# Will this change to a Trainium2 kernel pass its check?

The kernel runs 3 model parts in a row (ditxl, bertb, codegen350) on the 8 cores of one Trainium2 chip. It is written with Tile and Bass and kept as a source tree under src/, which a build step joins into one file. The check builds it, runs it in the instruction-level simulator with the race detector on, and compares the outputs with a reference. The source before the change passes.

## The change

~~~diff
--- a/src/bertb/heads.py
+++ b/src/bertb/heads.py
@@ -4,17 +4,19 @@
 from src.ditxl.config import NT as N
 BASE = dict(pe=4 * N + 4, max=2 * N, row=4, exp=2 * N, pv=2, mix=4)
 O_BANKS = (6, 7)
-def run(k, between, *fillers):
+def run(k, between, hooks):
     t, s, pe = k.t, k.s, k.pe
     a = attn.Heads(c.NT, c.E, c.AUG, c.SCALE, qkv.BANKS, O_BANKS, (t.b_qT0, t.b_qT1), (t.b_kT0, t.b_kT1), t.b_vA, t.b_pT, t.b_nmax, t.b_rec, t.b_mix, BASE)
+    hooks[("q",)]()
     pe.wait_ge(s.bq_act, 2)
     pe.wait_ge(s.bq_dve, 2)
     for i in range(c.NT):
         if i == 2:
             qkv.turn_v(k)
+            hooks[("v",)]()
             pe.wait_ge(s.bq_act, 4)
         attn.s_tile(k, a, 0, i), attn.maximum(k, a, 0, i)
     between()
     attn.row(k, a, 0, 0)
-    attn.second_half(k, a, *fillers)
+    attn.second_half(k, a, hooks)
 
--- a/src/bertb/load.py
+++ b/src/bertb/load.py
@@ -1,16 +1,16 @@
-from src.common.stream import cut, issue, issue_by_rank
+from src.common.stream import issue, issue_by_rank, parts
 from src.bertb import config as c
 ROW_DMAS = 10
 def rows(k):
-    t, sp = k.t, k.sp
-    sp.wait_ge(k.s.su_pool, 9)
+    t, pool = k.t, k.pool
+    pool.wait_ge(k.s.su_pool, 9)
     for at, name, n in (
         (c.B_V, "bertb_b_v", 6), (c.B_O, "bertb_b_o", 6), (c.G_A, "bertb_g_a", 6), (c.B_A, "bertb_b_a", 6), (c.B_DOWN, "bertb_b_down", 6),
         (c.G_M, "bertb_g_m", 6), (c.B_M, "bertb_b_m", 6), (c.C_GA, "codegen350_g_a", 8), (c.C_BA, "codegen350_b_a", 8),
         (c.C_UP, "codegen350_b_up", 4),
     ):
-        sp.dma_start(t.b_rows[at : at + n, :], k.ins[name].rearrange("(n p) -> n p", p=128)).then_inc(k.s.rows_b, 16)
-    sp.dma_start(t.b_up[:], k.ins["bertb_b_up"].rearrange("(n p) -> n p", p=128)).then_inc(k.s.rows_u, 16)
+        pool.dma_start(t.b_rows[at : at + n, :], k.ins[name].rearrange("(n p) -> n p", p=128)).then_inc(k.s.rows_b, 16)
+    pool.dma_start(t.b_up[:], k.ins["bertb_b_up"].rearrange("(n p) -> n p", p=128)).then_inc(k.s.rows_u, 16)
 def first(k):
     t, g = k.t, lambda n: k.ins["bertb_" + n]
     def mine(rank):
@@ -18,9 +18,9 @@
         small = [(t.b_rows[i : i + 2, :64], g("b_" + n)[at].rearrange("(h e) -> h e", e=64)) for i, n in ((c.B_Q, "q"), (c.B_K, "k"))]
         return small + [(t.b_wqkv[:, i], g("w_" + n)[:, at].rearrange("(k p) n -> p k n", p=128)) for i, n in enumerate("qkv")]
     issue_by_rank(k, "b_wqkv", 5, mine)
-    issue(k, "b_wo", *cut(t.b_wo, g("w_o").rearrange("(k p) n -> p k n", p=128)))
+    issue(k, "b_wo", *parts(t.b_wo, g("w_o").rearrange("(k p) n -> p k n", p=128), 3))
 def up(k):
-    issue(k, "b_wup", *cut(k.t.b_wup, k.ins["bertb_w_up"].rearrange("(k p) n -> p k n", p=128)))
+    issue(k, "b_wup", *parts(k.t.b_wup, k.ins["bertb_w_up"].rearrange("(k p) n -> p k n", p=128), 1))
 def down(k):
-    issue(k, "b_wdn", *cut(k.t.b_wdn, k.ins["bertb_w_down"].rearrange("(k p) n -> p k n", p=128)))
+    issue(k, "b_wdn", *parts(k.t.b_wdn, k.ins["bertb_w_down"].rearrange("(k p) n -> p k n", p=128), 2))
 
--- a/src/bertb/oproj.py
+++ b/src/bertb/oproj.py
@@ -11,7 +11,7 @@
     dve.tensor_tensor(t.b_xb[:], t.d_y[:, 0, : c.KC, :], t.b_cols[:, c.B_O : c.B_O + 6].unsqueeze(2).to_broadcast([128, c.KC, c.L]), ALU.add).then_inc(s.bo_dve, 1)
 def send_mix(k, at_mix):
     k.pool.wait_ge(k.s.at_mix, at_mix)
-    exchange.scatter(k, k.t.b_mr[:], k.t.b_mix[:], k.s.x_bmix, "R (S b) i f -> S (i b) R f")
+    exchange.scatter(k, k.t.b_mr[:], k.t.b_mix[:], k.s.x_bmix, "R (S b) i f -> S (i b) R f", k.s.sent_bmix)
 def project(k):
     t, s, pe, dve = k.t, k.s, k.pe, k.dve
     ps = k.bank(TURN, dt=BF)[:, : c.KC * c.L].rearrange("p (f l) -> p f l", l=c.L)
--- a/src/bertb/qkv.py
+++ b/src/bertb/qkv.py
@@ -26,7 +26,7 @@
     t, s = k.t, k.s
     f = slice(3 * p, 3 * p + 3)
     k.pool.wait_ge(s.rd_dve, 1 + 3 * p + 3)
-    exchange.gather(k, t.b_xa[:, :, f, :], t.d_y[:, 0, f, :], (s.x_hand0, s.x_hand1)[p], "R p k l -> S p R k l")
+    exchange.gather(k, t.b_xa[:, :, f, :], t.d_y[:, 0, f, :], (s.x_hand0, s.x_hand1)[p], "R p k l -> S p R k l", s.sent_hand)
 def products(k):
     t, s, pe = k.t, k.s, k.pe
     pe.wait_ge(s.dn_dve, 9)
--- a/src/codegen350/ff.py
+++ b/src/codegen350/ff.py
@@ -44,11 +44,13 @@
     act.copy(t.c_part[:, :512], k.bank(SHARE[0])[: c.B, :]).then_inc(s.cf_act, 1)
     dve.wait_ge(s.cf_pe, 3)
     dve.tensor_copy(t.c_part[:, 512:], k.bank(SHARE[1])[: c.B, :]).then_inc(s.cf_dve, 1)
-def finish(k):
-    t, s, pe, dve, pool = k.t, k.s, k.pe, k.dve, k.pool
+def send_share(k):
+    t, s, pool = k.t, k.s, k.pool
     pool.wait_ge(s.cf_act, 5)
     pool.wait_ge(s.cf_dve, 1)
     exchange.scatter(k, t.c_pr[:], t.c_part[:], s.x_part, "R t (S f) -> S t R f")
+def finish(k):
+    t, s, pe, dve, pool = k.t, k.s, k.pe, k.dve, k.pool
     ps = k.bank(SUM)[: c.B, :128]
     pe.wait_ge(s.x_part, exchange.RECV)
     for r in range(8):
--- a/src/codegen350/keys.py
+++ b/src/codegen350/keys.py
@@ -9,8 +9,8 @@
     v, i = tile(k, b)
     return v[:, i, :]
 ORDER = (6, 7, 8, 9, 10, 11, 0, 1, 2, 3, 4, 5)
-def turn(k, r, bank):
-    s, pe, engine = k.s, k.pe, (k.act, k.dve)[r % 2]
+def up(k, r, bank):
+    s, pe = k.s, k.pe
     first = c.GROUP * ORDER[r]
     v, i = tile(k, first)
     if i == 0:
@@ -19,6 +19,10 @@
     for b in range(c.GROUP):
         last = pe.transpose(ps[:, 128 * b : 128 * b + 128], v[:, i + b, :], k.t.ident[:])
     last.then_inc(s.ck_pe, 1)
+def back(k, r, bank):
+    s, engine = k.s, (k.act, k.dve)[r % 2]
+    v, i = tile(k, c.GROUP * ORDER[r])
+    ps = k.bank(bank, dt=BF)
     engine.wait_ge(s.ck_pe, r + 1)
     out, src = v[:, i : i + c.GROUP, :], ps.rearrange("p (b n) -> p b n", n=128)
     if engine is k.act:
@@ -27,7 +31,7 @@
         engine.tensor_copy(out, src).then_inc(s.ck_dve, 1)
 def turns(k, first, banks):
     for i, bank in enumerate(banks):
-        turn(k, first + i, bank)
+        up(k, first + i, bank), back(k, first + i, bank)
 def turned(k, engine, n):
     engine.wait_ge(k.s.ck_act, (n + 1) // 2)
     engine.wait_ge(k.s.ck_dve, n // 2)
--- a/src/codegen350/load.py
+++ b/src/codegen350/load.py
@@ -1,15 +1,15 @@
-from src.common.stream import cut, issue
+from src.common.stream import issue, parts
 from src.codegen350 import config as c
 def rows(k):
-    t, sp, g = k.t, k.sp, lambda n: k.ins["codegen350_" + n]
+    t, g = k.t, lambda n: k.ins["codegen350_" + n]
     for dst, src in ((t.c_cs[:, 0, :], g("cos")[:, :]), (t.c_cs[:, 1, :], g("sin")[:, :]), (t.c_bdn[:], g("b_down").rearrange("(a d) -> a d", a=1))):
-        sp.dma_start(dst, src).then_inc(k.s.rows_c, 16)
+        k.pool.dma_start(dst, src).then_inc(k.s.rows_c, 16)
 def piece(k, name, i, tile):
     src = k.ins["codegen350_" + name][c.PIECE * i : c.PIECE * (i + 1)]
     return tile[:], src.rearrange("b h (p two) e -> (h p) b (two e)", two=2)
 def keys(k, i):
     issue(k, f"c_k{i}", piece(k, "k_past", i, (k.t.c_k0, k.t.c_k1, k.t.c_k2, k.t.c_k3)[i]))
-COUNTS = {"late_q": 48, "late_u": 32, "late_f": 16 * (4 + 8), "late_v": 64}
+COUNTS = {"late_q": 48, "late_u": 32, "late_f": 16 * (2 + 2), "late_v": 64}
 def late(k, sem, dmas):
     for dst, src in dmas:
         k.sp.dma_start(dst, src).then_inc(sem, 16)
@@ -17,11 +17,11 @@
     late(k, k.s.late_q, [(k.t.c_wqkv[:, i], k.ins["codegen350_w_" + n].rearrange("(k p) n -> p k n", p=128)) for i, n in enumerate("qkv")])
 def ff(k, i):
     dst, name = ((k.t.c_wup, "w_up"), (k.t.c_wdn, "w_down"))[i]
-    late(k, (k.s.late_u, k.s.late_f)[i], cut(dst, k.ins["codegen350_" + name].rearrange("(k p) n -> p k n", p=128)))
+    late(k, (k.s.late_u, k.s.late_f)[i], parts(dst, k.ins["codegen350_" + name].rearrange("(k p) n -> p k n", p=128), dst.shape[1] // 2))
 def values(k, i):
     late(k, k.s.late_v, [piece(k, "v_past", i, (k.t.c_v0, k.t.c_v1, k.t.c_v2, k.t.c_v3)[i])])
 def out(k):
     src = k.ins["codegen350_w_o"].rearrange("(h e) n -> e h n", h=2)
     for i in range(2):
-        late(k, k.s.late_f, cut(k.t.c_wo[64 * i : 64 * i + 64], src))
+        late(k, k.s.late_f, [(k.t.c_wo[64 * i : 64 * i + 64], src)])
 
--- a/src/codegen350/qkv.py
+++ b/src/codegen350/qkv.py
@@ -7,7 +7,7 @@
 STATS = (0, 4)
 def hand_over(k):
     k.pool.wait_ge(k.s.bd_dve, 11)
-    exchange.gather(k, k.t.c_ya[:], k.t.b_y[:], k.s.x_hand_c, "R p k l -> S p R k l")
+    exchange.gather(k, k.t.c_ya[:], k.t.b_y[:], k.s.x_hand_c, "R p k l -> S p R k l", k.s.sent_hc)
 def ln(k):
     t, s = k.t, k.s
     base = {"pe": 0, "dve": 1, "act": -1}
@@ -20,10 +20,12 @@
     k.pe.wait_ge(s.cl_dve, 2)
     mean_pe(k, m, 1), center(k, m, 1)
 def ln_end(k):
-    t, s, m = k.t, k.s, ln(k)
+    t, m = k.t, ln(k)
     variance(k, m, 1), scaled(k, m, 1)
     affine(k, m, 1, t.c_hT[:], t.b_cols[:, 46:54], t.b_cols[:, 54:62], [j % c.XC for j in range(c.KC)])
-    k.dve.tensor_scalar(t.c_xm[:], t.c_x[:], t.c_first[:], None, ALU.mult).then_inc(s.cl_dve, 1)
+def own(k):
+    t = k.t
+    k.dve.tensor_scalar(t.c_xm[:], t.c_x[:], t.c_first[:], None, ALU.mult).then_inc(k.s.cl_dve, 1)
 def products(k):
     t, s, pe, dve, act = k.t, k.s, k.pe, k.dve, k.act
     for i, n in enumerate("qkv"):
--- a/src/codegen350/rot.py
+++ b/src/codegen350/rot.py
@@ -12,8 +12,8 @@
         (t.c_hrow[:, 0, 64:128], 0.0), (t.c_hrow[:, 1, 0:64], 0.0),
     ):
         dve.memset(out, value).then_inc(s.cr_dve, 1)
-def rotation(k, bank):
-    t, s, dve, pe = k.t, k.s, k.dve, k.pe
+def rows(k):
+    t, s, dve = k.t, k.s, k.dve
     dve.wait_ge(s.rows_c, 48)
     dve.wait_ge(s.cr_dve, 10)
     for h in range(2):
@@ -21,6 +21,8 @@
             at = slice(64 * h + odd, 64 * h + 32, 2)
             dve.tensor_copy(t.c_row[:, 0, at], t.c_cs[:, 0, :]).then_inc(s.cr_dve, 1)
             dve.tensor_scalar(t.c_row[:, 1, at], t.c_cs[:, 1, :], -1.0 if odd else 1.0, None, ALU.mult).then_inc(s.cr_dve, 1)
+def rotation(k, bank):
+    t, s, dve, pe = k.t, k.s, k.dve, k.pe
     pe.wait_ge(s.cr_dve, 18)
     ps = k.bank(bank)[:, 0:2]
     for i in range(2):
--- a/src/codegen350/scores.py
+++ b/src/codegen350/scores.py
@@ -31,6 +31,8 @@
     dve.reduce_max(t.c_nm[:], tp.rearrange("b r (h n) -> b h r n", h=2), axis=AX.XY, negate=True).then_inc(s.cs_dve, 1)
     dve.wait_ge(s.cs_dve, 3)
     dve.scalar_tensor_tensor(t.c_nmax[:], own, -1.0, t.c_nm[:], ALU.mult, ALU.min).then_inc(s.cs_dve, 1)
+def row(k):
+    t, s, pe, dve = k.t, k.s, k.pe, k.dve
     row = k.bank(ROW)[0:1, : 2 * c.B].rearrange("p (h b) -> p h b", h=2)
     pe.wait_ge(s.cs_dve, 4)
     for h in range(2):
--- a/src/common/attn.py
+++ b/src/common/attn.py
@@ -96,8 +96,9 @@
     dve.reciprocal(a.rec[:], o[:, :, a.e : a.e + 1]).then_inc(s.at_mix, 1)
     dve.wait_ge(s.at_mix, a.b["mix"] + 2 * h + 1)
     dve.tensor_mul(a.mix[:, :, a.e * h : a.e * h + a.e], o[:, :, : a.e], a.rec[:].to_broadcast([128, n, a.e])).then_inc(s.at_mix, 1)
-def second_half(k, a, first=None, second=None, third=None):
+def second_half(k, a, hooks):
     n = a.n
+    at = lambda *p: p in hooks and hooks[p]()
     row(k, a, 0, 1)
     empty_row(k, a, 0, 1, k.act)
     for i in range(n):
@@ -105,22 +106,20 @@
         maximum(k, a, 1, i)
         t_tile(k, a, 0, i)
         exp(k, a, 0, i)
-        if i == 0 and first:
-            first()
-        if i == 2 and second:
-            second()
+        at("T0", i)
         if i:
             pv(k, a, 0, i - 1)
-    if third:
-        third()
+    at("row1")
     row(k, a, 1, 0)
     empty_row(k, a, 1, 0, k.dve)
     pv(k, a, 0, n - 1)
     row(k, a, 1, 1)
     empty_row(k, a, 1, 1, k.dve)
+    at("row")
     for i in range(n):
         t_tile(k, a, 1, i)
         exp(k, a, 1, i)
+        at("T1", i)
         if i:
             pv(k, a, 1, i - 1)
         else:
--- a/src/common/exchange.py
+++ b/src/common/exchange.py
@@ -2,6 +2,10 @@
 RECV = 16
 SENT = 16
 TO0 = 4
+LAST = {"sent": 3, "sent_m1": 1, "sent_mix": 2, "sent_h2": 3, "sent_h2b": 3, "sent_hand": 2, "sent_bmix": 1, "sent_hc": 1, "sent_ff": 6, "sent_pair": 2}
+def all_sent(k, engine):
+    for name, n in LAST.items():
+        engine.wait_ge(getattr(k.s, name), n * SENT)
 def gather(k, every, mine, sem, pattern, sent=None):
     k.pool.remote_dma_broadcast_einops(every, mine, sem, sent or k.s.sent, repeat=pattern)
 def scatter(k, every, mine, sem, pattern, sent=None):
--- a/src/common/kernel.py
+++ b/src/common/kernel.py
@@ -13,7 +13,7 @@
         self.t = place_all(nc, plan)
         self.psum = psum
         self.ring = [getattr(self.s, n) for n in STREAM]
-        self.counts, self.landed = [0] * len(STREAM), {}
+        self.issued, self.counts, self.landed = 0, [0] * len(STREAM), {}
     def bank(self, b, n=1, dt=F32):
         v = self.psum[:, b * BANK : (b + n) * BANK]
         return v if dt == F32 else v.bitcast(dt)
--- a/src/common/sems.py
+++ b/src/common/sems.py
@@ -1,6 +1,6 @@
 from src.common.stream import NAMES as STREAM
 COMMON = (
-    "su_pool su_fix enda got0 end1 got1 end end2 late_q late_u late_f late_v sent sent_h2 sent_ff sent_pair sent0 own0 sent1 "
+    "su_pool su_fix enda got0 end1 got1 end end2 late_q late_u late_f late_v sent sent_m1 sent_mix sent_h2 sent_h2b sent_hand sent_bmix sent_hc sent_ff sent_pair sent0 own0 sent1 "
     "own1 sent2 own2 at_pe at_max at_row at_exp at_pv at_mix"
 ).split()
 DITXL = (
--- a/src/common/stream.py
+++ b/src/common/stream.py
@@ -1,26 +1,30 @@
-RING = 8
+RING = 3
 NAMES = [f"stream{i}" for i in range(RING)]
-PIECE = 256
-def cut(dst, src, n=PIECE):
-    return [(dst[:, :, a : a + n], src[:, :, a : a + n]) for a in range(0, dst.shape[2], n)]
-def begin(k, name, dmas):
-    i = len(k.landed)
-    sem, count = k.ring[i % RING], k.counts[i % RING]
-    if count:
-        k.sp.wait_ge(sem, count)
-    k.counts[i % RING] = count + 16 * dmas
-    k.landed[name] = sem, count + 16 * dmas
-    return sem
+def parts(dst, src, n):
+    return [(dst[:, a : min(a + n, dst.shape[1])], src[:, a : min(a + n, dst.shape[1])]) for a in range(0, dst.shape[1], n)]
+def slot(k, marks, wait=True):
+    i = k.issued % RING
+    if wait and k.counts[i]:
+        k.sp.wait_ge(k.ring[i], k.counts[i])
+    k.counts[i] += 16
+    k.issued += 1
+    marks[i] = k.counts[i]
+    return k.ring[i]
 def issue(k, name, *dmas):
-    sem = begin(k, name, len(dmas))
+    marks = k.landed[name] = {}
     for dst, src in dmas:
+        sem = slot(k, marks)
         k.sp.dma_start(dst, src).then_inc(sem, 16)
 def issue_by_rank(k, name, count, dmas_of):
-    sem = begin(k, name, count)
+    marks = k.landed[name] = {}
+    for i in range(RING):
+        k.sp.wait_ge(k.ring[i], k.counts[i])
+    sems = [slot(k, marks, False) for _ in range(count)]
     for arm in k.sp.switch_core_id(n=128):
-        for dst, src in dmas_of(arm.logical % 8):
+        for sem, (dst, src) in zip(sems, dmas_of(arm.logical % 8), strict=True):
             k.sp.dma_start(dst, src).then_inc(sem, 16)
 def landed(k, engine, *names):
     for n in names:
-        engine.wait_ge(*k.landed[n])
+        for i, count in k.landed[n].items():
+            engine.wait_ge(k.ring[i], count)
 
--- a/src/ditxl/down.py
+++ b/src/ditxl/down.py
@@ -3,7 +3,7 @@
 from src.common.stream import landed
 from src.ditxl import config as c
 BANKS = ((0, 4, 5), (2, 3, 1))
-SUM_BANKS = ((6, 7, 6), (1, 2, 1))
+SUM_BANKS = ((6, 7, 6), (3, 6, 7))
 def down(k, u, first, last_chunk):
     t, s, pe, dve = k.t, k.s, k.pe, k.dve
     if first == 0:
@@ -39,8 +39,8 @@
         pe.wait_ge(s.up_act, 5)
     else:
         pe.wait_ge(s.dn_dve, 18)
-    if p == 2:
-        pe.wait_ge(s.rd_dve, 10 * u + 4)
+    if p == 2 and u == 0:
+        pe.wait_ge(s.rd_dve, 4)
     for r in range(8):
         mm = pe.matmul(ps, t.ident[:], (t.d_pr0, t.d_pr1)[u][:, r, f, :], start=r == 0, stop=r == 7)
     mm.then_inc(s.rd_pe, 1)
--- a/src/ditxl/heads.py
+++ b/src/ditxl/heads.py
@@ -30,6 +30,6 @@
     pe.wait_ge(s.qv_act, 2)
     mod.second_sums(k, bank)
     attn.second_half(
-        k, a, lambda: mod.second_rest(k, bank), lambda: (columns.second_biases(k), mod.second_rows(k, bank)),
-        lambda: pe.wait_ge(s.md_dve, 9))
+        k, a, {("T0", 0): lambda: mod.second_rest(k, bank), ("T0", 2): lambda: (columns.second_biases(k), mod.second_rows(k, bank)),
+               ("row1",): lambda: pe.wait_ge(s.md_dve, 9)})
 
--- a/src/ditxl/load.py
+++ b/src/ditxl/load.py
@@ -1,4 +1,5 @@
-from src.common.stream import cut, issue, issue_by_rank, landed
+from src.common import exchange
+from src.common.stream import issue, issue_by_rank, landed, parts
 from src.ditxl import config as c
 def early(k):
     t, act, g = k.t, k.act, lambda n: k.ins["ditxl_" + n]
@@ -12,7 +13,7 @@
     k.act.dma_start(t.d_wqkv[:, 0], g("w_q")).then_inc(k.s.w_q, 16)
 def late_rows(k):
     g = k.ins["ditxl_w_v"].rearrange("(k p) n -> p k n", p=128)
-    k.pool.wait_ge(k.s.x_m1, 16)
+    k.pool.wait_ge(k.s.sent_m1, exchange.SENT)
     k.pool.dma_start(k.t.d_wqkv[:, 2], g).then_inc(k.s.w_v, 16)
 def rows(k):
     t, sp, g = k.t, k.sp, lambda n: k.ins["ditxl_" + n]
@@ -37,19 +38,19 @@
     issue(k, "d_wm1b", (t.d_wm1b[:], wm[128:144, :one]))
     for j in range(2, c.NT):
         tile(j)
-    k.sp.wait_ge(k.s.x_m1, 16)
+    k.sp.wait_ge(k.s.sent_m1, exchange.SENT)
     issue(k, "d_wk", (t.d_wqkv[:, 1], g("w_k").rearrange("(k p) n -> p k n", p=128)))
 def second(k):
     t, g = k.t, lambda n: k.ins["ditxl_" + n]
     kp = lambda w: w.rearrange("(k p) n -> p k n", p=128)
     wm, one, wdn = g("w_mod"), 128 * c.M1, kp(g("w_down")[0:512, :])
     xr = g("x").rearrange("(h r l) d -> r h l d", h=2, r=8)
-    issue(k, "d_wo", *cut(t.d_wo, kp(g("w_o")), 288))
+    issue(k, "d_wo", *parts(t.d_wo, kp(g("w_o")), 2))
     rows(k)
     k.sp.wait_ge(k.s.md_h, 6)
     k.sp.wait_ge(k.s.md_ha, 3)
     issue(k, "d_wm2", (t.d_wm2[:], wm[0:128, one:]), (t.d_wm2b[:], wm[128:144, one:]))
     issue_by_rank(k, "d_xo", 2, lambda r: [(t.d_xo[c.L * h : c.L * (h + 1), :], xr[r, h]) for h in range(2)])
-    issue(k, "d_wup", *cut(t.d_wup, kp(g("w_up")), 288))
-    issue(k, "d_wdn", *cut(t.d_wdn[:, :4, :], wdn, 288), (t.d_wdn[:64, 4, :], g("w_down")[512:576, :]))
+    issue(k, "d_wup", *parts(t.d_wup, kp(g("w_up")), 3))
+    issue(k, "d_wdn", *parts(t.d_wdn[:, :4, :], wdn, 2), (t.d_wdn[:64, 4, :], g("w_down")[512:576, :]))
 
--- a/src/ditxl/mod.py
+++ b/src/ditxl/mod.py
@@ -54,7 +54,7 @@
     sums(k, ps, t.d_wm1, range(c.M1), "d_wm1")
     rest(k, ps, t.d_wm1b, c.M1, "d_wm1b", t.d_m1, 1)
     rows(k, ps, c.M1, t.d_m1, t.d_m1r, 1, 3)
-    exchange.gather(k, t.d_m1a[:], t.d_m1r[:], k.s.x_m1, "R b f -> S b R f")
+    exchange.gather(k, t.d_m1a[:], t.d_m1r[:], k.s.x_m1, "R b f -> S b R f", k.s.sent_m1)
 def first_total(k, bank):
     total(k, bank, c.M1, k.t.d_m1a, k.s.x_m1, 3)
 def first_columns(k, bank):
--- a/src/ditxl/oproj.py
+++ b/src/ditxl/oproj.py
@@ -10,7 +10,7 @@
     t, s = k.t, k.s
     k.pool.wait_ge(s.at_mix, 4)
     for u, h in enumerate(c.HALVES):
-        exchange.scatter(k, t.d_mr[:, u], t.d_mix[64 * h : 64 * h + 64], (s.x_mix0, s.x_mix1)[u], "R (S a) j f -> S (a j) R f")
+        exchange.scatter(k, t.d_mr[:, u], t.d_mix[64 * h : 64 * h + 64], (s.x_mix0, s.x_mix1)[u], "R (S a) j f -> S (a j) R f", s.sent_mix)
 def sems(k, u):
     s = k.s
     return ((s.op0_pe, s.op0_dve, s.op0_act), (s.op1_pe, s.op1_dve, s.op1_act))[u]
@@ -63,5 +63,5 @@
         if p and u == 0:
             k.pool.wait_ge(s.sent_h2, exchange.SENT * p)
         f = slice(3 * p, 3 * p + 3)
-        exchange.gather(k, (t.d_h2a0, t.d_h2a1)[u][:, :, f, :], t.d_h2[:, u, f, :], getattr(s, f"x_h2_{u}{p}"), "R p k l -> S p R k l", sent=s.sent_h2)
+        exchange.gather(k, (t.d_h2a0, t.d_h2a1)[u][:, :, f, :], t.d_h2[:, u, f, :], getattr(s, f"x_h2_{u}{p}"), "R p k l -> S p R k l", (s.sent_h2, s.sent_h2b)[u])
 
--- a/src/plan.py
+++ b/src/plan.py
@@ -44,9 +44,8 @@
 LOADED = {"late_f": {"c_wdn", "c_wo"}, "late_v": {"c_v0", "c_v1", "c_v2", "c_v3"}}
 LATE = LOADED["late_f"] | LOADED["late_v"]
 NEW = {"c_nmax", "c_mrow", "c_ps", "c_dd", "c_u", "c_mix", "c_part"}
-SUM = {"c_part", "c_pr", "c_blk", "c_y", "ident"}
-NOT_FIRST = {"c_sb", "c_hid"}
-FIRST = {n for n, *_ in PLAN} - LATE - NEW - NOT_FIRST - SUM | {"ident"}
-SCORES = NOT_FIRST | {"c_k0", "c_k1", "c_k2", "c_k3", "c_qbd", "c_hT", "c_wup", "c_nm", "b_cols", "ident", "d_pr1", "d_mod", "d_r", "d_y", "d_out"}
-SECOND = NEW | LATE | {"c_sb", "c_nm", "c_p", "c_xm", "c_z", "c_v", "c_hid", "c_hrow", "c_fr", "c_bdn", "ones", "ident"}
+SUM = {"c_pr", "c_blk", "c_y", "ident"}
+FIRST = {n for n, *_ in PLAN} - LATE - NEW - SUM | {"ident"}
+SECOND = NEW | LATE | {"c_sb", "c_nm", "c_p", "c_xm", "c_z", "c_v", "c_hid", "c_hrow", "c_fr", "c_bdn", "c_pr", "ones", "ident"}
+SECOND |= {"d_wdn", "d_hid", "d_part", "d_pr1", "d_mod", "d_r", "d_y", "d_out"}
 
--- a/src/schedule.py
+++ b/src/schedule.py
@@ -1,14 +1,16 @@
 from concourse import mybir
 from src.bertb import ff, qkv as bqkv
 from src.bertb import heads as bheads
+from src.bertb import load as bload
 from src.bertb import oproj as boproj
 from src.bertb import out as bout
 from src.codegen350 import ff as cff
 from src.codegen350 import keys, rot, scores
 from src.codegen350 import qkv as cqkv
 from src import stream_order as stream
+from src.codegen350 import load as gload
 from src.codegen350.load import COUNTS
-from src.plan import FIRST, LOADED, SCORES, SECOND, SUM
+from src.plan import FIRST, LOADED, SECOND, SUM
 from src.common import exchange, setup
 from src.common.warm import warm
 from src.ditxl import columns, down, heads, ln1, load, mod, oproj, out, own, qkv, up
@@ -18,7 +20,7 @@
     load.short_rows(k)
     columns.first_biases(k, 6)
     mod.first(k, 7)
-    load.late_rows(k)
+    load.late_rows(k), bload.rows(k), gload.rows(k)
 def start(k):
     k.act.preload_act_table_set("exp_and_others")
     setup.constants(k)
@@ -41,8 +43,11 @@
     oproj.project(k, 1, 0, 1)
     oproj.ln2_end(k, 0), oproj.send_h2(k, 0)
     oproj.project(k, 1, 1)
+    k.pe.wait_ge(k.s.op0_act, 5)
+    keys.turns(k, 0, (6, 7, 3))
     up.up(k, 0, 0, 2)
     oproj.ln2_start(k, 1)
+    keys.turned(k, k.pe, 3)
     up.up(k, 0, 2)
     oproj.ln2_end(k, 1), oproj.send_h2(k, 1)
     k.act.preload_act_table(ACT.Gelu_apprx_tanh)
@@ -56,27 +61,30 @@
     down.down(k, 0, 7, 8)
     down.total(k, 0, 1), bqkv.hand_over(k, 1)
     down.down(k, 0, 8, 9), down.send(k, 0, 2)
-    rot.ranks(k), rot.masks(k), rot.rotation(k, 3)
-    for m in range(2):
-        up.late(k, m, m + 1), up.gelu(k, 1, m, m + 1)
+    rot.ranks(k), rot.masks(k), rot.rows(k)
+    up.late(k, 0, 1), up.gelu(k, 1, 0, 1)
     k.act.preload_act_table_set("natural_log_exp_and_others")
-    k.pe.wait_ge(k.s.cr_dve, rot.COLUMNS)
+    rot.rotation(k, 3)
 def bertb(k):
     bqkv.products(k), bqkv.empty(k)
-    bheads.run(k, lambda: (down.total(k, 0, 2), boproj.residual(k)), lambda: up.late(k, 2, 3, 0, 3), lambda: up.late(k, 2, 3, 3, 6), lambda: up.late(k, 2, 3, 6))
+    k.pe.wait_ge(k.s.cr_dve, rot.COLUMNS)
+    late = lambda m, bank, *span: lambda: up.late(k, m, bank, *span)
+    bheads.run(k, lambda: (down.total(k, 0, 2), boproj.residual(k)), {
+        ("q",): late(1, 2, 0, 3), ("v",): late(1, 2, 3, 6), ("T0", 0): late(1, 2, 6), ("T0", 1): late(2, 3, 0, 2), ("T0", 2): late(2, 3, 2, 4), ("row",): late(2, 3, 4, 7), ("T1", 0): late(2, 3, 7),
+    })
     boproj.send_mix(k, 8)
     k.pe.wait_ge(k.s.at_mix, 8)
-    k.pe.wait_ge(k.s.up_act, 7)
-    keys.turns(k, 0, (6, 7, 2))
+    k.pe.wait_ge(k.s.up_act, 6)
+    keys.turns(k, 3, (6, 7, 1))
     boproj.project(k)
-    keys.turned(k, k.pe, 3)
+    keys.turned(k, k.pe, 6)
     up.late(k, 3, 1, 0, 4)
     boproj.ln_start(k)
     up.late(k, 3, 1, 4)
     boproj.ln_end(k), ff.exchange_pair(k)
     up.late(k, 4, 0)
     k.act.preload_act_table(ACT.Gelu_apprx_tanh)
-    up.gelu(k, 1, 2, 3), up.gelu(k, 1, 3, 1), up.gelu(k, 1, 4, 0)
+    up.gelu(k, 1, 1, 2), up.gelu(k, 1, 2, 3), up.gelu(k, 1, 3, 1), up.gelu(k, 1, 4, 0)
     ff.up(k), ff.residual(k)
     k.act.preload_act_table_set("natural_log_exp_and_others")
     ff.down(k)
@@ -85,33 +93,32 @@
     down.down(k, 1, 1, 2)
     ff.ln_end(k), rot.zeros(k)
     cqkv.hand_over(k)
+    down.down(k, 1, 2, 3)
+    keys.turns(k, 6, (0, 4, 5))
+    k.pe.wait_ge(k.s.bd_act, 4)
+    bout.rows(k, 6)
+    down.down(k, 1, 3, 6)
+    k.pe.wait_ge(k.s.br_act, 1)
+    out.rows(k, 0)
     k.pool.wait_ge(k.s.x_hand_c, exchange.RECV)
-    down.down(k, 1, 2, 3), down.send(k, 1, 0)
-    keys.turns(k, 3, (0, 4, 5))
-    down.down(k, 1, 3, 5)
-    k.pe.wait_ge(k.s.bd_act, 4)
-    out.rows(k, 0)
-    keys.turned(k, k.pe, 6)
+    down.send(k, 1, 0), down.send(k, 1, 1)
+    down.down(k, 1, 6, 7)
+    keys.turned(k, k.pe, 8)
     down.residual(k, 1)
 def codegen350(k):
     cqkv.ln_start(k)
-    down.down(k, 1, 5, 6), down.send(k, 1, 1)
+    down.down(k, 1, 7, 8)
     cqkv.ln_end(k)
     k.pe.wait_ge(k.s.cl_act, 2)
-    k.pe.wait_ge(k.s.dn_dve, 15)
-    keys.turns(k, 6, (5, 2, 3))
+    k.pe.wait_ge(k.s.dn_dve, 16)
+    keys.turned(k, k.pe, 9)
+    for r, bank in ((9, 5), (10, 2), (11, 1)):
+        keys.up(k, r, bank)
+    keys.back(k, 10, 2)
     k.pe.wait_ge(k.s.ro_act, 2)
     cqkv.products(k)
-    keys.turned(k, k.pe, 8)
-    keys.turns(k, 9, (5, 1))
-    keys.turned(k, k.pe, 9)
-    keys.turns(k, 11, (3,))
-    down.down(k, 1, 6, 7)
-    k.pe.wait_ge(k.s.cq_act, 2)
-    bout.rows(k, 7)
-    keys.turned(k, k.pe, 12)
-    down.down(k, 1, 7, 9), down.send(k, 1, 2)
-def codegen350_scores(k):
+    keys.back(k, 9, 5), keys.back(k, 11, 1)
+    cqkv.own(k)
     k.act.preload_act_table(ACT.Gelu_apprx_tanh)
     k.pe.wait_ge(k.s.dn_dve, 17)
     cff.up(k, 0, 2)
@@ -120,18 +127,20 @@
     cff.up(k, 2, 4), cff.gelu(k)
     k.act.preload_act_table_set("natural_log_exp_and_others")
     k.pe.wait_ge(k.s.cq_dve, 4)
+def codegen350_end(k):
+    scores.maximum(k)
+    down.down(k, 1, 8, 9), down.send(k, 1, 2)
+    scores.row(k)
+    scores.exps(k)
+    cff.share_start(k)
+    cff.share_down(k, 0)
+    k.pe.wait_ge(k.s.dn_dve, 18)
+    scores.values(k)
+    cff.share_down(k, 1)
+    cff.share(k), cff.send_share(k)
     for p in range(3):
         down.total(k, 1, p)
     out.rows(k, 1)
-def codegen350_end(k):
-    scores.maximum(k)
-    scores.exps(k)
-    cff.share_start(k)
-    cff.share_down(k, 0)
-    k.pe.wait_ge(k.s.ro_act, 4)
-    scores.values(k)
-    cff.share_down(k, 1)
-    cff.share(k)
 def program(k):
     tc, nc, s, t = k.tc, k.nc, k.s, k.t
     k.y0 = [nc.dram_tensor(f"y0_rows{u}", [384, 1152], BF) for u in range(2)]
@@ -158,23 +167,17 @@
         exchange.wait_rank0(k.sp, [s.x_y1_0], 1, s.sent1, s.own1)
         k.sp.nop().then_inc(s.got0, 1)
     store((k.outs[0][384:768, :], k.y0[0][:, :]), (k.outs[1][:, :], k.y1[:, :]))
-    with tc.tile_critical(name="scores", done={(s.end1, 1): used(SCORES) + [k.psum[:]], (s.got1, 1): [k.y0[1][:, :]]}):
-        codegen350_scores(k)
-        k.dve.wait_ge(s.cf_act, 4)
-        k.dve.memset(t.c_nm[:], 0.0).then_inc(s.end1, 1)
+    with tc.tile_critical(name="softmax", done={(s.end, 1): used(SECOND) + [k.psum[:]], (s.got1, 1): [k.y0[1][:, :]]}):
+        codegen350_end(k)
+        k.dve.wait_ge(s.ro_act, 4)
+        k.dve.memset(t.c_nm[:], 0.0).then_inc(s.end, 1)
         exchange.wait_rank0(k.sp, [s.x_y0_1], 1, s.sent2, s.own2)
         k.sp.nop().then_inc(s.got1, 1)
     store((k.outs[0][0:384, :], k.y0[1][:, :]))
-    with tc.tile_critical(name="codegen350", done={(s.end, 1): used(SECOND) + [k.psum[:]]}):
-        codegen350_end(k)
-        k.dve.memset(t.c_nm[:], 0.0).then_inc(s.end, 1)
     with tc.tile_critical(name="sum", done={(s.end2, 1): used(SUM) + [k.psum[:]]}):
         cff.finish(k)
         k.sp.wait_ge(s.x_out, exchange.RECV)
         k.sp.nop().then_inc(s.end2, 1)
-        k.pool.wait_ge(s.sent, 10 * exchange.SENT)
-        k.pool.wait_ge(s.sent_h2, 6 * exchange.SENT)
-        k.pool.wait_ge(s.sent_pair, 2 * exchange.SENT)
-        k.pool.wait_ge(s.sent_ff, 6 * exchange.SENT)
+        exchange.all_sent(k, k.pool)
     store((k.outs[2].rearrange("t (r f) -> t r f", r=8), t.c_y[:]))
 
--- a/src/stream_order.py
+++ b/src/stream_order.py
@@ -1,31 +1,29 @@
 from src.bertb import load as b
 from src.codegen350 import load as g
-from src.common.exchange import RECV
+from src.common.exchange import SENT
 from src.ditxl import load as d
 def stream(k):
     s, wait = k.s, k.sp.wait_ge
     d.first(k)
     d.second(k)
     b.first(k)
-    b.rows(k)
     g.keys(k, 2)
-    g.rows(k)
-    wait(s.x_mix0, RECV)
+    wait(s.sent_mix, 2 * SENT)
     b.up(k)
-    wait(s.x_h2_02, RECV)
+    wait(s.sent_h2, 3 * SENT)
     g.keys(k, 3)
-    wait(s.x_hand1, RECV)
-    wait(s.at_pv, 2)
+    wait(s.sent_hand, 2 * SENT)
     b.down(k)
     g.keys(k, 0)
-    wait(s.x_bmix, RECV)
+    wait(s.sent_bmix, SENT)
     g.keys(k, 1)
-    wait(s.bo_pe, 3)
+    g.ff(k, 0)
+    wait(s.bd_pe, 2)
     g.qkv(k)
-    g.ff(k, 0)
-    g.values(k, 1), g.values(k, 2)
-    wait(s.x_hand_c, RECV)
-    g.values(k, 3), g.values(k, 0)
-    g.ff(k, 1), g.out(k)
+    g.values(k, 1)
+    wait(s.sent_hc, SENT)
+    g.values(k, 2), g.values(k, 3)
+    g.ff(k, 1)
+    g.values(k, 0), g.out(k)
     wait(s.late_v, 64)
 
~~~

## Review

The change touches the stream ring, the send semaphores, the PSUM banks and the tile plan. What order does src/schedule.py give to the phases, banks and waits before the change?

~~~text
$ cat -n src/schedule.py | sed -n '14,93p'
14	from src.ditxl import columns, down, heads, ln1, load, mod, oproj, out, own, qkv, up
15	BF, ACT = mybir.dt.bfloat16, mybir.ActivationFunctionType
16	def first_vectors(k):
17	    mod.silu(k)
18	    load.short_rows(k)
19	    columns.first_biases(k, 6)
20	    mod.first(k, 7)
21	    load.late_rows(k)
22	def start(k):
23	    k.act.preload_act_table_set("exp_and_others")
24	    setup.constants(k)
25	    load.early(k)
26	    qkv.fixed(k)
27	    mod.cond(k, 7)
28	    k.act.preload_act_table_set("natural_log_exp_and_others")
29	    ln1.ln1(k, lambda: first_vectors(k), lambda: mod.first_total(k, 7))
30	    mod.first_columns(k, 7)
31	    mod.apply_first(k)
32	def ditxl(k):
33	    heads.run(k)
34	    oproj.send_mix(k)
35	    mod.second_total(k, 4)
36	    own.own_rows(k, 4)
37	    bqkv.columns(k, 4)
38	    oproj.turn(k, 0), oproj.project(k, 0)
39	    oproj.turn(k, 1)
40	    oproj.ln2_start(k, 0)
41	    oproj.project(k, 1, 0, 1)
42	    oproj.ln2_end(k, 0), oproj.send_h2(k, 0)
43	    oproj.project(k, 1, 1)
44	    up.up(k, 0, 0, 2)
45	    oproj.ln2_start(k, 1)
46	    up.up(k, 0, 2)
47	    oproj.ln2_end(k, 1), oproj.send_h2(k, 1)
48	    k.act.preload_act_table(ACT.Gelu_apprx_tanh)
49	    up.up(k, 1), up.up(k, 2)
50	    bqkv.fixed(k)
51	    down.residual(k, 0)
52	    down.down(k, 0, 0, 3), down.send(k, 0, 0)
53	    down.down(k, 0, 3, 6), down.send(k, 0, 1)
54	    down.down(k, 0, 6, 7)
55	    down.total(k, 0, 0), bqkv.hand_over(k, 0)
56	    down.down(k, 0, 7, 8)
57	    down.total(k, 0, 1), bqkv.hand_over(k, 1)
58	    down.down(k, 0, 8, 9), down.send(k, 0, 2)
59	    rot.ranks(k), rot.masks(k), rot.rotation(k, 3)
60	    for m in range(2):
61	        up.late(k, m, m + 1), up.gelu(k, 1, m, m + 1)
62	    k.act.preload_act_table_set("natural_log_exp_and_others")
63	    k.pe.wait_ge(k.s.cr_dve, rot.COLUMNS)
64	def bertb(k):
65	    bqkv.products(k), bqkv.empty(k)
66	    bheads.run(k, lambda: (down.total(k, 0, 2), boproj.residual(k)), lambda: up.late(k, 2, 3, 0, 3), lambda: up.late(k, 2, 3, 3, 6), lambda: up.late(k, 2, 3, 6))
67	    boproj.send_mix(k, 8)
68	    k.pe.wait_ge(k.s.at_mix, 8)
69	    k.pe.wait_ge(k.s.up_act, 7)
70	    keys.turns(k, 0, (6, 7, 2))
71	    boproj.project(k)
72	    keys.turned(k, k.pe, 3)
73	    up.late(k, 3, 1, 0, 4)
74	    boproj.ln_start(k)
75	    up.late(k, 3, 1, 4)
76	    boproj.ln_end(k), ff.exchange_pair(k)
77	    up.late(k, 4, 0)
78	    k.act.preload_act_table(ACT.Gelu_apprx_tanh)
79	    up.gelu(k, 1, 2, 3), up.gelu(k, 1, 3, 1), up.gelu(k, 1, 4, 0)
80	    ff.up(k), ff.residual(k)
81	    k.act.preload_act_table_set("natural_log_exp_and_others")
82	    ff.down(k)
83	    down.down(k, 1, 0, 1)
84	    ff.ln_start(k)
85	    down.down(k, 1, 1, 2)
86	    ff.ln_end(k), rot.zeros(k)
87	    cqkv.hand_over(k)
88	    k.pool.wait_ge(k.s.x_hand_c, exchange.RECV)
89	    down.down(k, 1, 2, 3), down.send(k, 1, 0)
90	    keys.turns(k, 3, (0, 4, 5))
91	    down.down(k, 1, 3, 5)
92	    k.pe.wait_ge(k.s.bd_act, 4)
93	    out.rows(k, 0)
~~~

Those lines showed the order of ditxl, and of bertb up to line 93, with PSUM banks named at some of the calls. What do lines 94 to 173 show for codegen350 and for the critical sections with their done tiles?

~~~text
$ cat -n src/schedule.py | sed -n '94,173p'
94	    keys.turned(k, k.pe, 6)
95	    down.residual(k, 1)
96	def codegen350(k):
97	    cqkv.ln_start(k)
98	    down.down(k, 1, 5, 6), down.send(k, 1, 1)
99	    cqkv.ln_end(k)
100	    k.pe.wait_ge(k.s.cl_act, 2)
101	    k.pe.wait_ge(k.s.dn_dve, 15)
102	    keys.turns(k, 6, (5, 2, 3))
103	    k.pe.wait_ge(k.s.ro_act, 2)
104	    cqkv.products(k)
105	    keys.turned(k, k.pe, 8)
106	    keys.turns(k, 9, (5, 1))
107	    keys.turned(k, k.pe, 9)
108	    keys.turns(k, 11, (3,))
109	    down.down(k, 1, 6, 7)
110	    k.pe.wait_ge(k.s.cq_act, 2)
111	    bout.rows(k, 7)
112	    keys.turned(k, k.pe, 12)
113	    down.down(k, 1, 7, 9), down.send(k, 1, 2)
114	def codegen350_scores(k):
115	    k.act.preload_act_table(ACT.Gelu_apprx_tanh)
116	    k.pe.wait_ge(k.s.dn_dve, 17)
117	    cff.up(k, 0, 2)
118	    keys.turned(k, k.pe, 12)
119	    scores.scores(k)
120	    cff.up(k, 2, 4), cff.gelu(k)
121	    k.act.preload_act_table_set("natural_log_exp_and_others")
122	    k.pe.wait_ge(k.s.cq_dve, 4)
123	    for p in range(3):
124	        down.total(k, 1, p)
125	    out.rows(k, 1)
126	def codegen350_end(k):
127	    scores.maximum(k)
128	    scores.exps(k)
129	    cff.share_start(k)
130	    cff.share_down(k, 0)
131	    k.pe.wait_ge(k.s.ro_act, 4)
132	    scores.values(k)
133	    cff.share_down(k, 1)
134	    cff.share(k)
135	def program(k):
136	    tc, nc, s, t = k.tc, k.nc, k.s, k.t
137	    k.y0 = [nc.dram_tensor(f"y0_rows{u}", [384, 1152], BF) for u in range(2)]
138	    k.y1 = nc.dram_tensor("y1_rows", [384, 768], BF)
139	    def store(*pairs):
140	        for arm in tc.SwitchCoreId([mybir.EngineType.SP], n=128):
141	            if arm.logical % 8 == 0:
142	                for out, src in pairs:
143	                    nc.sync.dma_start(out, src)
144	    used = lambda names: [v[:] for n, v in vars(t).items() if n in names]
145	    first = {(s.enda, 1): used(FIRST) + [k.psum[:]], (s.got0, 1): [k.y0[0][:, :], k.y1[:, :]]}
146	    for n, tensors in LOADED.items():
147	        first[getattr(s, n), COUNTS[n]] = used(tensors)
148	    with tc.tile_critical(name="layers", done=first):
149	        stream.stream(k)
150	        start(k)
151	        ditxl(k)
152	        bertb(k)
153	        codegen350(k)
154	        k.dve.wait_ge(s.ck_act, 6)
155	        k.dve.wait_ge(s.cq_act, 2)
156	        k.dve.memset(t.c_nm[:], 0.0).then_inc(s.enda, 1)
157	        exchange.wait_rank0(k.sp, [s.x_y0_0], 1, s.sent0, s.own0)
158	        exchange.wait_rank0(k.sp, [s.x_y1_0], 1, s.sent1, s.own1)
159	        k.sp.nop().then_inc(s.got0, 1)
160	    store((k.outs[0][384:768, :], k.y0[0][:, :]), (k.outs[1][:, :], k.y1[:, :]))
161	    with tc.tile_critical(name="scores", done={(s.end1, 1): used(SCORES) + [k.psum[:]], (s.got1, 1): [k.y0[1][:, :]]}):
162	        codegen350_scores(k)
163	        k.dve.wait_ge(s.cf_act, 4)
164	        k.dve.memset(t.c_nm[:], 0.0).then_inc(s.end1, 1)
165	        exchange.wait_rank0(k.sp, [s.x_y0_1], 1, s.sent2, s.own2)
166	        k.sp.nop().then_inc(s.got1, 1)
167	    store((k.outs[0][0:384, :], k.y0[1][:, :]))
168	    with tc.tile_critical(name="codegen350", done={(s.end, 1): used(SECOND) + [k.psum[:]]}):
169	        codegen350_end(k)
170	        k.dve.memset(t.c_nm[:], 0.0).then_inc(s.end, 1)
171	    with tc.tile_critical(name="sum", done={(s.end2, 1): used(SUM) + [k.psum[:]]}):
172	        cff.finish(k)
173	        k.sp.wait_ge(s.x_out, exchange.RECV)
~~~

The change moves SUM_BANKS in src/ditxl/down.py. Which waits and banks does that file use in down and total?

~~~text
$ cat -n src/ditxl/down.py | sed -n '1,52p'
1	from src.common import exchange
2	from src.common.kernel import ALU
3	from src.common.stream import landed
4	from src.ditxl import config as c
5	BANKS = ((0, 4, 5), (2, 3, 1))
6	SUM_BANKS = ((6, 7, 6), (1, 2, 1))
7	def down(k, u, first, last_chunk):
8	    t, s, pe, dve = k.t, k.s, k.pe, k.dve
9	    if first == 0:
10	        if u == 0:
11	            landed(k, pe, "d_wdn")
12	            pe.wait_ge(s.op1_act, 6)
13	        else:
14	            dve.wait_ge(s.sent_ff, 3 * exchange.SENT)
15	    for m in range(first, last_chunk):
16	        if m >= 3:
17	            pe.wait_ge(s.dn_dve, 9 * u + m - 2)
18	        ps = k.bank(BANKS[u][m % 3])[:, :384]
19	        for j, n in enumerate(c.CHUNKS):
20	            if m == 0:
21	                pe.wait_ge(s.up_act, 5 * u + j + 1)
22	            mm = pe.matmul(ps, t.d_wdn[:n, j, 128 * m : 128 * m + 128], t.d_hid[:n, j, :], start=j == 0, stop=j == 4)
23	        mm.then_inc(s.dn_pe, 1)
24	        dve.wait_ge(s.dn_pe, 9 * u + m + 1)
25	        dve.tensor_copy(t.d_part[:, :, m, :], ps.rearrange("p (s l) -> p s l", s=8)).then_inc(s.dn_dve, 1)
26	def send(k, u, p):
27	    t, s, f = k.t, k.s, slice(3 * p, 3 * p + 3)
28	    k.pool.wait_ge(s.dn_dve, 9 * u + 3 * p + 3)
29	    exchange.scatter(k, (t.d_pr0, t.d_pr1)[u][:, :, f, :], t.d_part[:, :, f, :], getattr(s, f"x_ff_{u}{p}"), "R p S m l -> S p R m l", s.sent_ff)
30	def residual(k, u):
31	    t, dve = k.t, k.dve
32	    dve.tensor_tensor(t.d_r[:, u], t.d_r[:, u], t.d_mbd[:].unsqueeze(2).to_broadcast([128, c.KC, c.L]), ALU.add).then_inc(k.s.rd_dve, 1)
33	def total(k, u, p):
34	    t, s, pe, dve = k.t, k.s, k.pe, k.dve
35	    ps = k.bank(SUM_BANKS[u][p])[:, : 3 * c.L]
36	    f = slice(3 * p, 3 * p + 3)
37	    pe.wait_ge(getattr(s, f"x_ff_{u}{p}"), exchange.RECV)
38	    if u == 0:
39	        pe.wait_ge(s.up_act, 5)
40	    else:
41	        pe.wait_ge(s.dn_dve, 18)
42	    if p == 2:
43	        pe.wait_ge(s.rd_dve, 10 * u + 4)
44	    for r in range(8):
45	        mm = pe.matmul(ps, t.ident[:], (t.d_pr0, t.d_pr1)[u][:, r, f, :], start=r == 0, stop=r == 7)
46	    mm.then_inc(s.rd_pe, 1)
47	    dve.wait_ge(s.rd_pe, 3 * u + p + 1)
48	    if p == 0:
49	        dve.wait_ge(s.rd_dve, 10 * u + 1)
50	    for m in range(3):
51	        j = 3 * p + m
52	        dve.scalar_tensor_tensor(t.d_y[:, u, j, :], ps[:, c.L * m : c.L * m + c.L], t.d_mod[:, 3, j : j + 1], t.d_r[:, u, j, :], ALU.mult, ALU.add).then_inc(s.rd_dve, 1)
~~~

Line 6 of src/ditxl/down.py sets SUM_BANKS, which total reads and the change moves. What banks, waits and increments does src/codegen350/scores.py hold?

~~~text
$ cat -n src/codegen350/scores.py | sed -n '1,80p'
1	from src.common.kernel import ACT, ALU, AX, BF
2	from src.codegen350 import config as c
3	from src.codegen350.keys import key_t
4	S, TURN, SELF, ROW, SP, DEN, OUT = 0, 4, 5, 6, 7, 1, 2
5	def four(k, bank):
6	    return k.bank(bank)[:, : 4 * c.B].rearrange("p (i b) -> p i b", i=4)
7	def scores(k):
8	    t, s, pe, dve = k.t, k.s, k.pe, k.dve
9	    ps = four(k, S)
10	    pe.wait_ge(s.cq_dve, 3)
11	    for b in range(c.B):
12	        last = pe.matmul(ps[:, :, b], key_t(k, b), t.c_qbd[:, :, b], start=b == 0, stop=False, skip_group_check=True)
13	    last.then_inc(s.cs_pe, 1)
14	    dve.wait_ge(s.cs_pe, 1)
15	    for h in range(2):
16	        at = slice(64 * h, 64 * h + 64)
17	        dve.tensor_copy(t.c_sb[at], ps[at, 2 * h : 2 * h + 2, :]).then_inc(s.cs_dve, 1)
18	def maximum(k):
19	    t, s, pe, dve = k.t, k.s, k.pe, k.dve
20	    tp = k.bank(TURN, dt=BF)[: c.B, :256].rearrange("b (r n) -> b r n", r=2)
21	    own = k.bank(SELF)[: c.B, :2]
22	    pe.wait_ge(s.cs_dve, 2)
23	    pe.wait_ge(s.cq_dve, 4)
24	    pe.wait_ge(s.cq_act, 2)
25	    for r in range(2):
26	        pe.transpose(tp[:, r, :], t.c_sb[:, r, :], t.ident[:])
27	    for h in range(2):
28	        last = pe.matmul(own[:, h : h + 1], t.c_z[:, h, :], t.ones[:64, 0:1], start=True, stop=True)
29	    last.then_inc(s.cs_pe, 1)
30	    dve.wait_ge(s.cs_pe, 2)
31	    dve.reduce_max(t.c_nm[:], tp.rearrange("b r (h n) -> b h r n", h=2), axis=AX.XY, negate=True).then_inc(s.cs_dve, 1)
32	    dve.wait_ge(s.cs_dve, 3)
33	    dve.scalar_tensor_tensor(t.c_nmax[:], own, -1.0, t.c_nm[:], ALU.mult, ALU.min).then_inc(s.cs_dve, 1)
34	    row = k.bank(ROW)[0:1, : 2 * c.B].rearrange("p (h b) -> p h b", h=2)
35	    pe.wait_ge(s.cs_dve, 4)
36	    for h in range(2):
37	        last = pe.matmul(row[:, h, :], t.c_nmax[:, h : h + 1], t.ident[: c.B, : c.B], start=True, stop=True)
38	    last.then_inc(s.cs_pe, 1)
39	    dve.wait_ge(s.cs_pe, 3)
40	    dve.tensor_copy(t.c_mrow[:], row).then_inc(s.cs_dve, 1)
41	def exps(k):
42	    t, s, pe, act = k.t, k.s, k.pe, k.act
43	    ps, sp = four(k, S), k.bank(SP)[:, : 2 * c.B]
44	    flat = lambda v: v.rearrange("p h b -> p (h b)")
45	    pe.wait_ge(s.cs_dve, 5)
46	    for h in range(2):
47	        pe.matmul(ps, t.c_hrow[:, h, :], t.c_mrow[:, h : h + 1, :].to_broadcast([1, 4, c.B]), start=False, stop=h == 1, skip_group_check=True)
48	    pe.matmul(sp, t.ones[:64, :], flat(t.c_z[:]), start=True, stop=False)
49	    pe.matmul(sp, t.ones[0:1, :], flat(t.c_mrow[:]), start=False, stop=True).then_inc(s.cs_pe, 1)
50	    act.wait_ge(s.cs_pe, 4)
51	    for h in range(2):
52	        at = slice(64 * h, 64 * h + 64)
53	        act.activation(t.c_p[at, 2 * h : 2 * h + 2, :], ps[at, 2 * h : 2 * h + 2, :], ACT.Exp, scale=c.SCALE).then_inc(s.cs_act, 1)
54	    act.activation(flat(t.c_ps[:]), sp, ACT.Exp, scale=c.SCALE).then_inc(s.cs_act, 1)
55	def values(k):
56	    t, s, pe, act, dve = k.t, k.s, k.pe, k.act, k.dve
57	    den = k.bank(DEN)[:, : 2 * c.B].rearrange("p (h b) -> p h b", h=2)
58	    out = four(k, OUT)
59	    by_head = lambda v: v.rearrange("p (h r) b -> p h r b", h=2)
60	    pe.wait_ge(s.cs_act, 2)
61	    for r in range(2):
62	        last = pe.matmul(den, t.ones[:], by_head(t.c_p[:])[:, :, r, :], start=r == 0, stop=r == 1)
63	    last.then_inc(s.cs_pe, 1)
64	    for b in range(c.B):
65	        v = (t.c_v0, t.c_v1, t.c_v2, t.c_v3)[b // c.PIECE][:, b % c.PIECE, :]
66	        last = pe.matmul(out[:, :, b], v, t.c_p[:, :, b], start=True, stop=True)
67	    last.then_inc(s.cs_pe, 1)
68	    dve.wait_ge(s.cs_act, 3)
69	    dve.wait_ge(s.cs_pe, 5)
70	    dve.tensor_add(t.c_dd[:], den, t.c_ps[:]).then_inc(s.cs_dve, 1)
71	    act.wait_ge(s.cs_dve, 6)
72	    act.activation(t.c_dd[:], t.c_dd[:], ACT.Ln).then_inc(s.cs_act, 1)
73	    act.wait_ge(s.cs_act, 4)
74	    act.activation(t.c_dd[:], t.c_dd[:], ACT.Exp, scale=-1.0).then_inc(s.cs_act, 1)
75	    dve.wait_ge(s.cq_act, 2)
76	    dve.tensor_mul(t.c_u[:], t.c_ps[:64], t.c_v[:]).then_inc(s.cs_dve, 1)
77	    o = by_head(out)
78	    dve.wait_ge(s.cs_pe, 6)
79	    dve.wait_ge(s.cs_dve, 7)
80	    dve.tensor_add(t.c_u[:], t.c_u[:], o[:64, :, 0, :]).then_inc(s.cs_dve, 1)
~~~

src/codegen350/scores.py uses banks 0, 4, 5, 6, 7, 1 and 2 with cs counts. Which banks and cf waits does src/codegen350/ff.py give up, gelu, share_start, share_down and share?

~~~text
$ cat -n src/codegen350/ff.py | sed -n '1,60p'
1	from src.common import exchange
2	from src.common.kernel import ACT
3	from src.codegen350 import config as c
4	from src.codegen350.load import COUNTS
5	HID, SHARE, SUM = 3, (4, 5), 6
6	def up(k, first, last_chunk):
7	    t, s, pe = k.t, k.s, k.pe
8	    ps = k.bank(HID)[:, : 4 * c.B].rearrange("p (m b) -> p m b", m=4)
9	    if first == 0:
10	        pe.wait_ge(s.late_u, COUNTS["late_u"])
11	    for m in range(first, last_chunk):
12	        for j in range(c.KC):
13	            last = pe.matmul(ps[:, m, :], t.c_wup[:, j, 128 * m : 128 * m + 128], t.c_hT[:, j, :], start=j == 0, stop=j == c.KC - 1)
14	    if last_chunk == 4:
15	        last.then_inc(s.cf_pe, 1)
16	def gelu(k):
17	    t, s = k.t, k.s
18	    ps = k.bank(HID)[:, : 4 * c.B].rearrange("p (m b) -> p m b", m=4)
19	    k.act.wait_ge(s.cf_pe, 1)
20	    for m in range(4):
21	        k.act.activation(t.c_hid[:, m, :], ps[:, m, :], ACT.Gelu_apprx_tanh, bias=t.b_cols[:, 62 + m : 63 + m]).then_inc(s.cf_act, 1)
22	def share_start(k):
23	    t, s, pe = k.t, k.s, k.pe
24	    pe.wait_ge(s.cl_dve, 13)
25	    for a in range(2):
26	        o, at = k.bank(SHARE[a])[: c.B, :], slice(512 * a, 512 * a + 512)
27	        pe.matmul(o, t.c_fr[:], t.c_bdn[:, at], start=True, stop=False, skip_group_check=True)
28	        for i in range(4):
29	            pe.matmul(o[:, 128 * i : 128 * i + 128], t.c_xm[:, (4 * a + i) % c.XC, :], t.ident[:], start=False, stop=False, skip_group_check=True)
30	def share_down(k, a):
31	    o, at = k.bank(SHARE[a])[: c.B, :], slice(512 * a, 512 * a + 512)
32	    k.pe.wait_ge(k.s.cf_act, 4)
33	    for m in range(4):
34	        k.pe.matmul(o, k.t.c_hid[:, m, :], k.t.c_wdn[:, m, at], start=False, stop=False, skip_group_check=True)
35	def share(k):
36	    t, s, pe, act, dve = k.t, k.s, k.pe, k.act, k.dve
37	    pe.wait_ge(s.cs_dve, 10)
38	    for a in range(2):
39	        o, at = k.bank(SHARE[a])[: c.B, :], slice(512 * a, 512 * a + 512)
40	        for h in range(2):
41	            last = pe.matmul(o, t.c_mix[:, h, :], t.c_wo[:, h, at], start=False, stop=h == 1, skip_group_check=True)
42	        last.then_inc(s.cf_pe, 1)
43	    act.wait_ge(s.cf_pe, 2)
44	    act.copy(t.c_part[:, :512], k.bank(SHARE[0])[: c.B, :]).then_inc(s.cf_act, 1)
45	    dve.wait_ge(s.cf_pe, 3)
46	    dve.tensor_copy(t.c_part[:, 512:], k.bank(SHARE[1])[: c.B, :]).then_inc(s.cf_dve, 1)
47	def finish(k):
48	    t, s, pe, dve, pool = k.t, k.s, k.pe, k.dve, k.pool
49	    pool.wait_ge(s.cf_act, 5)
50	    pool.wait_ge(s.cf_dve, 1)
51	    exchange.scatter(k, t.c_pr[:], t.c_part[:], s.x_part, "R t (S f) -> S t R f")
52	    ps = k.bank(SUM)[: c.B, :128]
53	    pe.wait_ge(s.x_part, exchange.RECV)
54	    for r in range(8):
55	        last = pe.matmul(ps, t.ident[: c.B, : c.B], t.c_pr[:, r, :], start=r == 0, stop=r == 7)
56	    last.then_inc(s.cf_pe, 1)
57	    dve.wait_ge(s.cf_pe, 4)
58	    dve.tensor_copy(t.c_blk[:], ps).then_inc(s.cf_dve, 1)
59	    pool.wait_ge(s.cf_dve, 2)
60	    exchange.gather(k, t.c_y[:], t.c_blk[:], s.x_out, "R t f -> S t R f")
~~~

share_down waits cf_act 4 before later bank 3 use; send_share now precedes the totals, so a remote core's c_part may arrive in c_pr earlier. Where does src/codegen350/plan.py place c_pr, c_part and the rest?

~~~text
$ cat -n src/codegen350/plan.py | sed -n '1,40p'
1	from concourse import mybir
2	from src.common.arena import run
3	from src.codegen350.config import B, D, KC, PIECE, XC
4	BF, F32 = mybir.dt.bfloat16, mybir.dt.float32
5	CACHE = [128, PIECE, 128]
6	def consts(at):
7	    f, z = "load", "cout"
8	    return run(
9	        at,
10	        ("c_rot", [128, 128], BF, f, z), ("c_rot4", [128, 4, 128], BF, f, z), ("c_swap", [128, 64, 2], BF, f, z), ("c_row", [1, 2, 128], F32, f, z), ("c_cs", [1, 2, 16], BF, f, z),
11	        ("c_one", [1, 1], F32, f, z), ("c_csc", [128, 2], F32, f, z), ("c_hrow", [1, 2, 128], BF, f, z),
12	        ("c_first", [128, 1], F32, f, z), ("c_fr", [1, B], BF, f, z), ("c_bdn", [1, D], BF, f, z),
13	    )
14	def key(at, i, first):
15	    return run(at, (f"c_k{i}", CACHE, BF, first, "cattn"))
16	def received(at):
17	    return run(at, ("c_ya", [128, 8, XC, 48], BF, "boproj", "cqkv"))
18	def values(at, first, *pieces):
19	    return run(at, *((f"c_v{i}", CACHE, BF, first, "cattn") for i in pieces))
20	def wo(at):
21	    return run(at, ("c_wo", [128, 2, D], BF, "battn", "cout"))
22	def wqkv(at):
23	    return run(at, ("c_wqkv", [128, 3, KC, 128], BF, "bup", "cqkv"))
24	def wup(at):
25	    return run(at, ("c_wup", [128, KC, 512], BF, "oproj", "cattn"))
26	def wdn(at):
27	    return run(at, ("c_wdn", [128, 4, D], BF, "bout", "cout"))
28	def acts(at):
29	    f, x, h = "bdn", [128, XC, B], [128, B]
30	    return run(
31	        at,
32	        ("c_x", x, BF, "bout", "cout"), ("c_c", x, BF, "cqkv", "cqkv"), ("c_sq", x, BF, "cqkv", "cqkv"), ("c_rstd", h, F32, "cqkv", "cqkv"),
33	        ("c_t", x, BF, "cqkv", "cqkv"), ("c_hT", [128, KC, B], BF, "cqkv", "cattn"),
34	        ("c_q", h, BF, "cqkv", "cattn"), ("c_k", h, BF, "cqkv", "cattn"), ("c_v", [64, 2, B], BF, "cqkv", "cattn"), ("c_qbd", [128, 4, B], BF, "cqkv", "cattn"),
35	        ("c_z", [64, 2, B], BF, "cqkv", "cattn"), ("c_sb", [128, 2, B], BF, "cattn", "cattn"), ("c_nm", [B, 2], F32, "cattn", "cattn"),
36	        ("c_nmax", [B, 2], BF, "cattn", "cattn"), ("c_mrow", [1, 2, B], BF, "cattn", "cattn"), ("c_p", [128, 4, B], BF, f, "cattn"),
37	        ("c_ps", [128, 2, B], F32, "cattn", "cattn"), ("c_dd", [128, 2, B], F32, "cattn", "cattn"), ("c_u", [64, 2, B], F32, "cattn", "cattn"), ("c_mix", [128, 2, B], BF, "cattn", "cout"),
38	        ("c_hid", [128, 4, B], BF, "cattn", "cout"), ("c_xm", x, BF, "cqkv", "cout"), ("c_part", [B, D], BF, "cout", "cout"),
39	        ("c_pr", [B, 8, 128], BF, "cqkv", "cout"), ("c_blk", [B, 128], BF, "cout", "cout"), ("c_y", [B, 8, 128], BF, "cqkv", "cout"),
40	    )
~~~

c_pr is live from cqkv and c_x from bout, but the addresses sit elsewhere. How does src/plan.py stack these runs?

~~~text
$ cat -n src/plan.py | sed -n '1,51p'
1	from concourse import mybir
2	from src.common.arena import BASE, END, run
3	from src.bertb import plan as b
4	from src.codegen350 import plan as c
5	from src.ditxl import plan as d
6	BF, F32 = mybir.dt.bfloat16, mybir.dt.float32
7	f, z = "load", "cout"
8	CONST, at = run(
9	    0,
10	    ("ident", [128, 128], BF, f, z), ("ones", [128, 128], BF, f, z), ("ident_f", [128, 128], F32, f, z), ("eps6", [128, 1], F32, f, z), ("eps5", [128, 1], F32, f, z),
11	)
12	D_COLS, at = d.columns(at)
13	B_COLS, at = b.columns(at)
14	C_CONSTS, EARLY_AT = c.consts(at)
15	EARLY, MIDDLE_AT = d.early(EARLY_AT)
16	D_FF, b_ff_at = d.ff(EARLY_AT)
17	B_FF, c_wup_at = b.ff(b_ff_at)
18	C_WDN, _ = c.wdn(b_ff_at)
19	C_WUP, k0_at = c.wup(c_wup_at)
20	K0, k0_end = c.key(k0_at, 0, "oproj")
21	V3, _ = c.values(EARLY_AT, "bqkv", 3)
22	C_RECEIVED, received_end = c.received(EARLY_AT + 9216)
23	MIDDLE, ROWS_AT = d.middle(MIDDLE_AT)
24	ff_at = MIDDLE_AT + 20736
25	K1, v_at = c.key(MIDDLE_AT, 1, "upc")
26	V12, v_end = c.values(v_at, "upc", 1, 2)
27	B_ROWS, over_wo_end = b.rows(v_end)
28	B_OVER_UP, v0_at = b.over_up(ff_at)
29	V0, over_up_end = c.values(v0_at, "bup", 0)
30	ROWS, FIRST_AT = d.rows(ROWS_AT)
31	B_ACTS, acts_end = b.acts(ROWS_AT)
32	C_WO, _ = c.wo(ROWS_AT)
33	B_FIRST, k2_at = b.first(FIRST_AT)
34	C_WQKV, _ = c.wqkv(FIRST_AT)
35	C_ACTS, c_acts_end = c.acts(FIRST_AT + 13824)
36	K2, k3_at = c.key(k2_at, 2, "load")
37	K3, end = c.key(k3_at, 3, "load")
38	PLAN = CONST + D_COLS + B_COLS + C_CONSTS + EARLY + D_FF + B_FF + C_WDN + C_WUP + V3 + C_RECEIVED + MIDDLE + V12 + B_ROWS + B_OVER_UP + V0
39	PLAN += ROWS + B_ACTS + C_WO + B_FIRST + C_WQKV + C_ACTS + K0 + K1 + K2 + K3
40	FREE = END - BASE - end
41	assert received_end <= EARLY_AT + 2 * 6912 and k0_end <= MIDDLE_AT and over_wo_end <= ff_at and over_up_end <= ff_at + 10368
42	assert c_acts_end <= k2_at and acts_end <= FIRST_AT, (c_acts_end - k2_at, acts_end - FIRST_AT)
43	assert FREE >= 0, FREE
44	LOADED = {"late_f": {"c_wdn", "c_wo"}, "late_v": {"c_v0", "c_v1", "c_v2", "c_v3"}}
45	LATE = LOADED["late_f"] | LOADED["late_v"]
46	NEW = {"c_nmax", "c_mrow", "c_ps", "c_dd", "c_u", "c_mix", "c_part"}
47	SUM = {"c_part", "c_pr", "c_blk", "c_y", "ident"}
48	NOT_FIRST = {"c_sb", "c_hid"}
49	FIRST = {n for n, *_ in PLAN} - LATE - NEW - NOT_FIRST - SUM | {"ident"}
50	SCORES = NOT_FIRST | {"c_k0", "c_k1", "c_k2", "c_k3", "c_qbd", "c_hT", "c_wup", "c_nm", "b_cols", "ident", "d_pr1", "d_mod", "d_r", "d_y", "d_out"}
51	SECOND = NEW | LATE | {"c_sb", "c_nm", "c_p", "c_xm", "c_z", "c_v", "c_hid", "c_hrow", "c_fr", "c_bdn", "ones", "ident"}
~~~

Those lines stack C_WDN and B_FF from b_ff_at, C_WQKV from FIRST_AT and C_ACTS from FIRST_AT + 13824. What sizes and phases does src/bertb/plan.py give for rows, acts, first, ff and over_up?

~~~text
$ cat -n src/bertb/plan.py | sed -n '1,32p'
1	from concourse import mybir
2	from src.common.arena import run
3	from src.bertb.config import D, E, HC, KC, L, NT, ROWS, T, V
4	BF, F32 = mybir.dt.bfloat16, mybir.dt.float32
5	def columns(at):
6	    return run(at, ("b_rows", [ROWS, 128], BF, "load", "qkv"), ("b_cols", [128, ROWS], F32, "qkv", "cout"), ("b_up", [HC, 128], BF, "load", "bup"))
7	def first(at):
8	    return run(
9	        at,
10	        ("b_wqkv", [128, 3, KC, 128], BF, "load", "bqkv"), ("b_wo", [128, KC, D], BF, "load", "boproj"), ("b_pT", [128, 2, NT, T], BF, "battn", "battn"),
11	        ("b_wup", [128, KC, 128 * HC], BF, "load", "bup"),
12	    )
13	def ff(at):
14	    return run(at, ("b_wdn", [128, HC, D], BF, "oproj", "bdn"))
15	def rows(at):
16	    return run(at, ("b_out", [L, D], BF, "bout", "bout"))
17	def over_up(at):
18	    return run(at, ("b_hid", [128, V, L], BF, "bup", "bdn"))
19	def acts(at):
20	    ch = [128, KC, L]
21	    return run(
22	        at,
23	        ("b_xa", [128, 8, KC, L], BF, "upc", "bqkv"),
24	        *((f"b_{n}{h}", [128, T], BF, "upc", "battn") for n in ("qT", "kT") for h in range(2)),
25	        ("b_vT", [128, T], BF, "bqkv", "bqkv"), ("b_vA", [128, NT, 2, E + 1], BF, "upc", "battn"),
26	        ("b_nmax", [128, 2 * NT], BF, "battn", "battn"), ("b_rec", [128, NT, 1], F32, "battn", "battn"),
27	        ("b_mix", [128, NT, 128], BF, "battn", "battn"), ("b_mr", [L, 8, 128], BF, "upc", "boproj"), ("b_mT", ch, BF, "boproj", "boproj"),
28	        ("b_xb", ch, F32, "bqkv", "bdn"), ("b_r", ch, F32, "boproj", "bdn"), ("b_rb", ch, BF, "boproj", "bdn"), ("b_c", ch, BF, "boproj", "bdn"),
29	        ("b_sq", ch, BF, "boproj", "bdn"), ("b_rstd", [128, L], F32, "boproj", "bdn"), ("b_t", ch, BF, "boproj", "bdn"),
30	        ("b_x1", ch, BF, "boproj", "bdn"), ("b_y", ch, BF, "bdn", "bout"),
31	        ("b_x1p", ch, BF, "boproj", "bdn"), ("b_sh", ch, BF, "bdn", "bdn"), ("b_shp", ch, BF, "boproj", "bdn"),
32	    )
~~~

The plans put C_WDN on b_wdn, and C_ACTS, which holds c_pr, at FIRST_AT + 13824, inside the span that B_FIRST fills from FIRST_AT. Which banks, reads of b_wup and counts of bd_pe and bd_dve does src/bertb/ff.py have?

~~~text
$ cat -n src/bertb/ff.py | sed -n '1,80p'
1	from src.common import exchange
2	from src.common.kernel import ACT, ALU
3	from src.common.norm_t import Norm, affine, center, copies, mean_pe, scaled, variance
4	from src.common.stream import landed
5	from src.bertb import config as c
6	UP, OWN, OTHER, STATS = (4, 5, 6), (0, 4), (7, 5), (6, 7)
7	PER = c.V // 3
8	FIRST = 4
9	def exchange_pair(k):
10	    t, s = k.t, k.s
11	    exchange.to_pair(k, [
12	        (t.b_x1p[:], t.b_x1[:], s.x_pair0, [(s.bo_dve, 12)]), (t.b_shp[:], t.b_sh[:], s.x_pair1, [(s.bs_dve, 1), (s.bu_act, 4)]),
13	    ])
14	def up(k):
15	    t, s, pe, act = k.t, k.s, k.pe, k.act
16	    pe.wait_ge(s.rows_u, 16)
17	    at = lambda q, i: k.bank(UP[q])[:, c.L * i : c.L * i + c.L]
18	    for q in range(3):
19	        if q == 2:
20	            pe.wait_ge(s.bo_dve, 5)
21	        for i in range(PER):
22	            m = (PER * q + i) % c.HC
23	            pe.matmul(at(q, i), t.b_up[:], t.ident[: c.HC, m : m + 1].to_broadcast([c.HC, c.L]), start=i == 0, stop=False, skip_group_check=True)
24	    landed(k, pe, "b_wup")
25	    for q in range(3):
26	        for i in range(PER):
27	            v = PER * q + i
28	            m, x = v % c.HC, t.b_x1 if v < c.HC else t.b_x1p
29	            if v == c.HC:
30	                pe.wait_ge(s.x_pair0, exchange.RECV)
31	            for j in range(c.KC):
32	                if v == 0:
33	                    pe.wait_ge(s.bo_dve, 7 + j)
34	                last = pe.matmul(at(q, i), t.b_wup[:, j, 128 * m : 128 * m + 128], x[:, j, :], start=False, stop=j == c.KC - 1, skip_group_check=True)
35	        last.then_inc(s.bu_pe, 1)
36	        act.wait_ge(s.bu_pe, q + 1)
37	        act.activation(t.b_hid[:, PER * q : PER * q + PER, :], k.bank(UP[q])[:, : PER * c.L].rearrange("p (m l) -> p m l", l=c.L), ACT.Gelu_apprx_tanh).then_inc(s.bu_act, 1)
38	def residual(k):
39	    t, s, dve = k.t, k.s, k.dve
40	    dve.wait_ge(s.bo_dve, 12)
41	    dve.tensor_tensor(t.b_xb[:], t.b_x1[:], t.b_cols[:, c.B_DOWN : c.B_DOWN + 6].unsqueeze(2).to_broadcast([128, c.KC, c.L]), ALU.add).then_inc(s.bd_dve, 1)
42	def products(k, banks, tokens, chunks, a):
43	    t = k.t
44	    for f in range(3):
45	        out, at = k.bank(banks[a])[:, c.L * f : c.L * f + c.L], 128 * (3 * a + f)
46	        for m in chunks:
47	            last = k.pe.matmul(out, t.b_wdn[:, m, at : at + 128], t.b_hid[:, c.HC * tokens + m, :], start=m == 0 and f == 0, stop=m == c.HC - 1, skip_group_check=True)
48	    return last
49	def down(k):
50	    t, s, pe, act, dve = k.t, k.s, k.pe, k.act, k.dve
51	    half = lambda banks, a: k.bank(banks[a])[:, : 3 * c.L].rearrange("p (f l) -> p f l", l=c.L)
52	    landed(k, pe, "b_wdn")
53	    pe.wait_ge(s.up_act, 10)
54	    pe.wait_ge(s.bu_act, 1)
55	    for a in range(2):
56	        products(k, OWN, 0, range(FIRST), a)
57	    pe.wait_ge(s.bu_act, 3)
58	    for a in range(2):
59	        products(k, OTHER, 1, range(c.HC), a).then_inc(s.bd_pe, 1)
60	    dve.wait_ge(s.bd_pe, 1)
61	    dve.tensor_copy(t.b_sh[:, :3, :], half(OTHER, 0)).then_inc(s.bs_dve, 1)
62	    act.wait_ge(s.bd_pe, 2)
63	    act.copy(t.b_sh[:, 3:, :], half(OTHER, 1)).then_inc(s.bu_act, 1)
64	    for a in range(2):
65	        products(k, OWN, 0, range(FIRST, c.HC), a).then_inc(s.bd_pe, 1)
66	    dve.wait_ge(s.bd_dve, 1)
67	    for a in range(2):
68	        f = slice(3 * a, 3 * a + 3)
69	        dve.wait_ge(s.bd_pe, 3 + a)
70	        dve.tensor_tensor(t.b_r[:, f, :], half(OWN, a), t.b_xb[:, f, :], ALU.add).then_inc(s.bs_dve, 1)
71	    dve.wait_ge(s.x_pair1, exchange.RECV)
72	    for a in range(2):
73	        f = slice(3 * a, 3 * a + 3)
74	        dve.wait_ge(s.bs_dve, 2 + a)
75	        dve.tensor_tensor(t.b_r[:, f, :], t.b_r[:, f, :], t.b_shp[:, f, :], ALU.add).then_inc(s.bd_dve, 1)
76	def ln(k):
77	    t, s = k.t, k.s
78	    return Norm(t.b_r[:], t.b_rb[:], t.b_c[:], t.b_sq[:], t.b_rstd[:], t.b_t[:], t.eps5[:], c.D, STATS, (s.bd_pe, s.bd_dve, s.bd_act), {"pe": 4, "dve": 1, "act": 0})
79	def ln_start(k):
80	    m = ln(k)
~~~

By the plan the c_pr bytes likely lie over b_wup, which ff.up reads. Which banks and cl, cq counts does src/codegen350/qkv.py use in products, given that key turns r = 9 and 11 are now copied back from banks 5 and 1 after it, and turn r = 10 from bank 2 before it?

~~~text
$ cat -n src/codegen350/qkv.py | sed -n '1,60p'
1	from src.common import exchange
2	from src.common.kernel import ALU
3	from src.common.norm_t import Norm, affine, center, mean_pe, scaled, variance
4	from src.codegen350 import config as c
5	from src.codegen350.load import COUNTS
6	BANKS = {"q": 4, "k": 6, "v": 7, "qr": 0, "kr": 6}
7	STATS = (0, 4)
8	def hand_over(k):
9	    k.pool.wait_ge(k.s.bd_dve, 11)
10	    exchange.gather(k, k.t.c_ya[:], k.t.b_y[:], k.s.x_hand_c, "R p k l -> S p R k l")
11	def ln(k):
12	    t, s = k.t, k.s
13	    base = {"pe": 0, "dve": 1, "act": -1}
14	    return Norm(t.c_x[:], t.c_x[:], t.c_c[:], t.c_sq[:], t.c_rstd[:], t.c_t[:], t.eps5[:], c.D, STATS, (s.cl_pe, s.cl_dve, s.cl_act), base, c.SUMS)
15	def ln_start(k):
16	    t, s, m = k.t, k.s, ln(k)
17	    k.dve.wait_ge(s.x_hand_c, exchange.RECV)
18	    for i in range(2):
19	        k.dve.tensor_copy(t.c_x[:, :, 48 * i : 48 * i + 48], t.c_ya[:, 6 + i, :, :]).then_inc(s.cl_dve, 1)
20	    k.pe.wait_ge(s.cl_dve, 2)
21	    mean_pe(k, m, 1), center(k, m, 1)
22	def ln_end(k):
23	    t, s, m = k.t, k.s, ln(k)
24	    variance(k, m, 1), scaled(k, m, 1)
25	    affine(k, m, 1, t.c_hT[:], t.b_cols[:, 46:54], t.b_cols[:, 54:62], [j % c.XC for j in range(c.KC)])
26	    k.dve.tensor_scalar(t.c_xm[:], t.c_x[:], t.c_first[:], None, ALU.mult).then_inc(s.cl_dve, 1)
27	def products(k):
28	    t, s, pe, dve, act = k.t, k.s, k.pe, k.dve, k.act
29	    for i, n in enumerate("qkv"):
30	        ps = k.bank(BANKS[n])[:, : c.B]
31	        if i == 0:
32	            pe.wait_ge(s.late_q, COUNTS["late_q"])
33	        for j in range(c.KC):
34	            if i == 0:
35	                pe.wait_ge(s.cl_dve, 5 + j)
36	            last = pe.matmul(ps, t.c_wqkv[:, i, j, :], t.c_hT[:, j, :], start=j == 0, stop=j == c.KC - 1)
37	        last.then_inc(s.cq_pe, 1)
38	    act.wait_ge(s.cq_pe, 3)
39	    for h in range(2):
40	        act.copy(t.c_v[:, h, :], k.bank(BANKS["v"])[64 * h : 64 * h + 64, : c.B]).then_inc(s.cq_act, 1)
41	    qr = k.bank(BANKS["qr"])[:, : 4 * c.B].rearrange("p (i b) -> p i b", i=4)
42	    kr = k.bank(BANKS["kr"])[:, : 2 * c.B].rearrange("p (h b) -> p h b", h=2)
43	    dve.wait_ge(s.cq_pe, 1)
44	    dve.tensor_copy(t.c_q[:], k.bank(BANKS["q"])[:, : c.B]).then_inc(s.cq_dve, 1)
45	    pe.wait_ge(s.cq_dve, 1)
46	    for i in range(4):
47	        last = pe.matmul(qr[:, i, :], t.c_rot4[:, i, :], t.c_q[:], start=True, stop=True)
48	    last.then_inc(s.cq_pe, 1)
49	    dve.wait_ge(s.cq_pe, 2)
50	    dve.tensor_copy(t.c_k[:], k.bank(BANKS["k"])[:, : c.B]).then_inc(s.cq_dve, 1)
51	    dve.wait_ge(s.cq_pe, 4)
52	    dve.tensor_copy(t.c_qbd[:], qr).then_inc(s.cq_dve, 1)
53	    pe.wait_ge(s.cq_dve, 2)
54	    for h in range(2):
55	        last = pe.matmul(kr[:, h, :], t.c_rot4[:, 2 * h, :], t.c_k[:], start=True, stop=True)
56	    last.then_inc(s.cq_pe, 1)
57	    dve.wait_ge(s.cq_pe, 5)
58	    dve.wait_ge(s.cq_dve, 3)
59	    own = t.c_qbd[:64].rearrange("p (h r) b -> p h r b", h=2)[:, :, 0, :]
60	    dve.tensor_mul(t.c_z[:], own, kr[:64]).then_inc(s.cq_dve, 1)
~~~

products uses banks 4, 6, 7 and 0, so 5, 2 and 1 are clear across it, and own stays the last cl_dve increment. Which banks and waits does src/ditxl/out.py use in rows, whose second run now follows the totals in banks 3, 6 and 7 at the end?

~~~text
$ grep -rnE . src/ditxl/out.py
1:from src.common import exchange
2:from src.common.kernel import BF
3:from src.ditxl import config as c
4:BANKS = ((6, 7), (1, 2))
5:def rows(k, u):
6:    t, s, pe, act = k.t, k.s, k.pe, k.act
7:    pe.wait_ge(s.rd_dve, 10 * u + 10)
8:    for i, (b, f0, n) in enumerate(((BANKS[u][0], 0, 5), (BANKS[u][1], 5, 4))):
9:        ps = k.bank(b, dt=BF)[: c.L, :]
10:        for f in range(n):
11:            last = pe.transpose(ps[:, 128 * f : 128 * f + 128], t.d_y[:, u, f0 + f, :], t.ident[:])
12:        last.then_inc(s.ro_pe, 1)
13:        act.wait_ge(s.ro_pe, 2 * u + i + 1)
14:        act.copy(t.d_out[:, u, 128 * f0 : 128 * (f0 + n)], ps[:, : 128 * n]).then_inc(s.ro_act, 1)
15:    k.pool.wait_ge(s.ro_act, 2 * u + 2)
16:    exchange.to_rank0(k, lambda r: k.y0[u][c.L * r : c.L * (r + 1), :], t.d_out[:, u, :], *((s.x_y0_0, s.sent0, s.own0), (s.x_y0_1, s.sent2, s.own2))[u])
~~~

out.rows(k, 1) takes banks 1 and 2 after rd_dve 20. Which cs_dve increments close src/codegen350/scores.py, so that share's wait for 10 covers the reads of bank 2 before out.rows(k, 1)?

~~~text
$ cat -n src/codegen350/scores.py | sed -n '68,84p'
68	    dve.wait_ge(s.cs_act, 3)
69	    dve.wait_ge(s.cs_pe, 5)
70	    dve.tensor_add(t.c_dd[:], den, t.c_ps[:]).then_inc(s.cs_dve, 1)
71	    act.wait_ge(s.cs_dve, 6)
72	    act.activation(t.c_dd[:], t.c_dd[:], ACT.Ln).then_inc(s.cs_act, 1)
73	    act.wait_ge(s.cs_act, 4)
74	    act.activation(t.c_dd[:], t.c_dd[:], ACT.Exp, scale=-1.0).then_inc(s.cs_act, 1)
75	    dve.wait_ge(s.cq_act, 2)
76	    dve.tensor_mul(t.c_u[:], t.c_ps[:64], t.c_v[:]).then_inc(s.cs_dve, 1)
77	    o = by_head(out)
78	    dve.wait_ge(s.cs_pe, 6)
79	    dve.wait_ge(s.cs_dve, 7)
80	    dve.tensor_add(t.c_u[:], t.c_u[:], o[:64, :, 0, :]).then_inc(s.cs_dve, 1)
81	    dve.wait_ge(s.cs_act, 5)
82	    dve.tensor_mul(t.c_mix[64:128], o[64:128, :, 1, :], t.c_dd[64:128]).then_inc(s.cs_dve, 1)
83	    dve.wait_ge(s.cs_dve, 8)
84	    dve.tensor_mul(t.c_mix[:64], t.c_u[:], t.c_dd[:64]).then_inc(s.cs_dve, 1)
~~~

cs_dve reaches 10 only after DVE's bank 2 reads at lines 80 and 82, so out.rows(k, 1) is clear.

## Verdict

1. The change re-deals the stream over a ring of three semaphores, splits the send semaphores, moves row loads to Pool, reorders banks, and merges the scores section into layers and softmax.
2. Rings: slot waits for the last count on its semaphore, except in issue_by_rank, which first drains all three. landed waits for a name's last count on each semaphore it used. late_u 32, late_f 64 match the parts.
3. Loads: bd_pe 2 and sent_hc follow PE's last reads under c_wqkv and c_wdn.
4. Banks: products uses 4, 6, 7, 0, so keys in 5, 2, 1 survive; dn_dve 16, 17 and 18 guard 2, 3 and 1. Totals in 3, 6, 7 follow cf_act 4, cs_dve 5 and cs_dve 10.
5. Heaviest risk: c_part is now sent to remote c_pr before the totals in program order. By the plan c_pr likely lies over b_wup, but the sender has x_hand_c, which each receiver sends after its ff.up, so this is ordered.
6. c_hid is read after cf_act 4; SECOND lists what softmax uses. Still open but judged small: how Tile treats the merged sections.

Forecast: passes.

## The check

~~~text
tile_stack_ditxl_bertb_codegen350.py: 43 modules, 1917 lines
Relative error of output 0 in the simulator: 2.491e-03
Relative error of output 1 in the simulator: 5.730e-03
Relative error of output 2 in the simulator: 7.382e-03
1 passed
~~~

## What the pass rests on

The check passed, which agrees with the answer but does not tell which guard mattered. Many of the waits look covered by DVE order, whereas op0_act 5 before the early keys has no printed second cover. Does the kernel fail when PE no longer waits for it?

The new early keys.turns(k, 0, (6, 7, 3)) writes bank 7, which variance of the first ln2 filled and ACT's Ln reads as op0_act 5. PE awaits op0_act 5 just before. PE's next waits, for c_k2, concern the stream. Without the wait, PE's transposes of group 7 into bank 7 are unordered with the Ln, so the race detector should stop the run.

~~~diff
--- a/src/schedule.py
+++ b/src/schedule.py
@@ -43,7 +43,6 @@
     oproj.project(k, 1, 0, 1)
     oproj.ln2_end(k, 0), oproj.send_h2(k, 0)
     oproj.project(k, 1, 1)
-    k.pe.wait_ge(k.s.op0_act, 5)
     keys.turns(k, 0, (6, 7, 3))
     up.up(k, 0, 0, 2)
     oproj.ln2_start(k, 1)
~~~

A data race: the race detector likely raises RaceCondition on PSUM bank 7, between PE's transpose of keys into that bank and ACT's Ln in variance at line 36 of src/common/norm_t.py.

~~~text
tile_stack_ditxl_bertb_codegen350.py: 43 modules, 1916 lines
E   concourse.bass_interp.WorkerRaceCondition: Worker process crashed during simulation: 1 (exit code 1), 2 (exit code 1), 3 (exit code 1), 4 (exit code 1), 5 (exit code 1), 6 (exit code 1), 7 (exit code 1), 8 (exit code 1)
E   Worker 1 raised bass_rust.PsumBankConflict: PSUM bank conflict (core 0): PE WRITE(banks) and the earlier Activation READ(banks) both use PSUM bank 7, partitions 0-31, and nothing orders them: the earlier instruction is Activation instruction #47 and engine PE is only synchronized with Activation instructions through #46. Two engines may not access one 2048-byte PSUM bank within the same 32-partition quadrant at the same time, reads included and whether or not their bytes overlap (here partitions 0-127 on Activation and 0-127 on PE): the bank is one single-ported RAM per partition and the hardware does not arbitrate. On trn2 the NEFF runs to completion and NRT reports TRAINIUM_NC_ERROR_TYPE_PSUM_COLLISION (NRT_EXEC_COMPLETED_WITH_ERR, code 1004), a colliding read can return corrupted data and a colliding Activation or DVE write is mostly dropped; measured for every pairing of a PE write, an Activation read or write and a DVE read or write in one block, clean across quadrants and across banks. Order the two with a semaphore wait, or put them on different banks. (neuron-cc's schedul
E   Prior Instruction I-2573 : ACT Activation wait:S[op0_pe]>=6 out=[dt.float32@timed_kernel/d_rstd_180_set:[[96, 128], [1, 48]]] in=[dt.float32@banks_set+3584:[[4096, 128], [1, 48]], dt.float32@timed_kernel/eps6_97_set:[[1, 128], [1, 1]], 1, 0] func=ActivationFunctionType.Ln  update:S[op0_act]++1 layer=timed_kernel
E   Current Instruction I-2669 :  PE Matmult out=[dt.bfloat16@banks_set+7168:[[8192, 128], [1, 128]]] in=[dt.bfloat16@timed_kernel/ident_94_set:[[128, 128], [1, 128]], dt.bfloat16@timed_kernel/c_k2_246_set+1024:[[3072, 128], [1, 128]]] start_tensor_calc=True stop_tensor_calc=True is_transpose=True tile_size=(128, 128) tile_position=(0, 0)  layer=timed_kernel
E   Prior READ AP: PhysicalAccessPattern(ap=[[4096, 128], [1, 48]], offset=3584, dtype=dt.float32, dynamic_ap_info=None, memref='banks', memsetref='banks_set', shape_register=None, bass_ap=None)
E   Current WRITE AP: PhysicalAccessPattern(ap=[[8192, 128], [1, 128]], offset=7168, dtype=dt.bfloat16, dynamic_ap_info=None, memref='banks', memsetref='banks_set', shape_register=None, bass_ap=None)
E   Prior Instruction Traceback:
E     File "test_sim_stack_ditxl_bertb_codegen350.py", line 1161, in test_tile_stack_ditxl_bertb_codegen350
E       _rtest()
E     File "test_sim_stack_ditxl_bertb_codegen350.py", line 867, in test_tile_stack_ditxl_bertb_codegen350
E       _ret = tile_stack_ditxl_bertb_codegen350_kernel(tc, ins, outs)
E     File "src/main.py:28, in tile_stack_ditxl_bertb_codegen350_kernel
E       schedule__program(k)
E     File "src/schedule.py:159, in schedule__program
E       schedule__ditxl(k)
E     File "src/schedule.py:44, in schedule__ditxl
E       ditxl_oproj__ln2_end(k, 0), ditxl_oproj__send_h2(k, 0)
E     File "src/ditxl/oproj.py:58, in ditxl_oproj__ln2_end
E       common_norm_t__variance(k, m, 3), common_norm_t__scaled(k, m, 3), common_norm_t__affine(k, m, 3, t.d_h2[:, u], t.d_mod[:, 2, :], t.d_mod[:, 1, :])
E     File "src/common/norm_t.py:36, in common_norm_t__variance
E       k.act.activation(m.rstd, ps, common_kernel__ACT.Ln, bias=m.eps).then_inc(m.act, 1)
E   Current Instruction Traceback:
E     File "test_sim_stack_ditxl_bertb_codegen350.py", line 1161, in test_tile_stack_ditxl_bertb_codegen350
E       _rtest()
E     File "test_sim_stack_ditxl_bertb_codegen350.py", line 867, in test_tile_stack_ditxl_bertb_codegen350
E       _ret = tile_stack_ditxl_bertb_codegen350_kernel(tc, ins, outs)
E     File "src/main.py:28, in tile_stack_ditxl_bertb_codegen350_kernel
E       schedule__program(k)
E     File "src/schedule.py:159, in schedule__program
E       schedule__ditxl(k)
E     File "src/schedule.py:46, in schedule__ditxl
E       codegen350_keys__turns(k, 0, (6, 7, 3))
E     File "src/codegen350/keys.py:34, in codegen350_keys__turns
E       codegen350_keys__up(k, first + i, bank), codegen350_keys__back(k, first + i, bank)
E     File "src/codegen350/keys.py:20, in codegen350_keys__up
E       last = pe.transpose(ps[:, 128 * b : 128 * b + 128], v[:, i + b, :], k.t.ident[:])
E   (The other workers' errors are in this exception's `raised`, and on stderr.)
1 failed
~~~

## Why

The early keys.turns(k, 0, (6, 7, 3)) in src/schedule.py reuses PSUM bank 7 after the first ln2. In the change PE first waits for op0_act 5. With only this wait removed, the run stopped with PsumBankConflict on bank 7 between PE's transpose at line 20 of src/codegen350/keys.py and ACT's Ln at line 36 of src/common/norm_t.py, which reads that bank and raises op0_act; with the wait, the check passed. The runs do not isolate the other orders of the change, such as x_hand_c ahead of c_pr or the ring counts.

What held was PE's next write to bank 7 standing behind a signal from that Ln or from a later ACT compute instruction; what failed was such a write with neither.

Read before the verdict: src/schedule.py:14-93, src/schedule.py:94-173, src/ditxl/down.py:1-52, src/codegen350/scores.py:1-80, src/codegen350/ff.py:1-60, src/codegen350/plan.py:1-40, src/plan.py:1-51, src/bertb/plan.py:1-32, src/bertb/ff.py:1-80, src/codegen350/qkv.py:1-60, src/codegen350/scores.py:68-84.
